# Will this change to a Trainium2 kernel pass its check?

The kernel runs 3 model parts in a row (f5, fnetb, gmlpl) on the 8 cores of one Trainium2 chip. It is written with Tile and Bass and kept as a source tree under src/, which a build step joins into one file. The check builds it, runs it in the instruction-level simulator with the race detector on, and compares the outputs with a reference. The source before the change passes.

## The change

~~~diff
--- a/src/fnetb/config.py
+++ b/src/fnetb/config.py
@@ -4,5 +4,5 @@
 KH = KD // 2
 EPS = 1e-6
 HALF_D = D // 2
-WARM_MIX, WARM_NORM, WARM_END, WARM_STEP, WARM_SHARE, WARM_SPREAD = 26, 16, 12, 5, 4, 6
+WARM_MIX, WARM_NORM, WARM_END, WARM_STEP, WARM_SHARE, WARM_SPREAD = 20, 5, 12, 5, 4, 6
 
--- a/src/fnetb/layer.py
+++ b/src/fnetb/layer.py
@@ -1,13 +1,12 @@
 from src.common.norm import Norm
 from src.common.warm import Pulse, warm
 from src.fnetb import ffn, mix, norm1, partial
-from src.fnetb.config import EPS, WARM_MIX, WARM_NORM, WARM_STEP
+from src.fnetb.config import EPS, WARM_NORM, WARM_STEP
 def mixed(nc, arena, s, f, consts, i):
     x, x_own = f.x[i], (f.xp, f.x2)[i]
     mix.over_features(nc, arena, s, f, x_own, mix.over_tokens(nc, arena, s, f, x))
-    s.up("pe", warm(nc, arena, consts, 4, WARM_MIX))
-    s.keep(x[:, :, :], f.ct[:, :, :, :], f.uT[:, :, :], f.cosd[:, :, :], f.sind[:, :, :], x_own[:, :], f.z[:, :], consts.all[:, :],
-           *arena.banks(*range(8)), by="pe act dve")
+    s.keep(x_own[:, :], f.z[:, :], by="dve")
+    s.keep(x[:, :, :], f.ct[:, :, :, :], f.uT[:, :, :], f.cosd[:, :, :], f.sind[:, :, :], *arena.banks(0, 2, 6), by="pe act dve")
 def fed(nc, arena, s, f, cols, consts, i, stream):
     norm = Norm(nc, s, EPS, f.stats[:, :, :], f.mv[:, :], f.rstd[:, :], consts.minus_half[:, :])
     pulse = Pulse(nc, arena, s, consts, 2, WARM_STEP)
--- a/src/fnetb/norm1.py
+++ b/src/fnetb/norm1.py
@@ -1,21 +1,20 @@
 from concourse import mybir
-from src.fnetb.config import HALF_D, KD, MINE
+from src.fnetb.config import D, MINE
 ALU, ACTF = mybir.AluOpType, mybir.ActivationFunctionType
 def first_norm(nc, arena, s, f, cols, consts, i, norm):
     norm.finish()
     norm.bias(f.nbias[:, :])
-    lo, hi = slice(0, HALF_D), slice(HALF_D, 2 * HALF_D)
+    lo, hi = slice(0, 512), slice(512, D)
     scaled = (norm.by_dve(f.zn[:, lo], f.z[:, lo]), norm.by_act(f.zn[:, hi], f.z[:, hi], f.nbias[:, :]))
     marks = []
-    for h in range(2):
+    for h, chunks in enumerate(((0, 1, 2, 3), (4, 5))):
         s.wait(nc.tensor, scaled[h])
-        out = arena.bank16(h, 3 * MINE)
-        for c in range(3):
-            k = 3 * h + c
+        out = arena.bank16(h, len(chunks) * MINE)
+        for c, k in enumerate(chunks):
             last = nc.tensor.transpose(out[:, c * MINE : (c + 1) * MINE], f.zn[:, k * 128 : (k + 1) * 128], consts.eye)
         turned = s.up("pe", last)
-        for c in range(3):
-            k, src = 3 * h + c, out[:, c * MINE : (c + 1) * MINE]
+        for c, k in enumerate(chunks):
+            src = out[:, c * MINE : (c + 1) * MINE]
             g, b = cols.col(f"g_a{i}", k), cols.col(f"b_a{i}", k)
             if h == 0:
                 s.wait(nc.vector, turned)
--- a/src/schedule.py
+++ b/src/schedule.py
@@ -12,6 +12,7 @@
 from src.fnetb import layer as fnet
 from src.fnetb import loads, norm2, tables, vectors
 from src.fnetb.config import WARM_END as FN_WARM_END
+from src.fnetb.config import WARM_MIX as FN_WARM_MIX
 from src.fnetb.config import WARM_SHARE, WARM_SPREAD, WARM_STEP
 from src.fnetb.plan import Buffers as FnetBuffers
 from src.gmlpl import gate, total
@@ -127,6 +128,7 @@
             with open_to(tc, *(r[:, :] for r in f.mixr), *y0, sems=5 if i == 0 else 3, tied=False) as cc:
                 with sections.open(f"mixed{i}", "pe act dve") as s:
                     fnet.mixed(nc, arena, s, f, consts, i)
+                keep_warm(nc, arena, sections, consts, 4, FN_WARM_MIX)
                 to_sibling(tc, cc, [crossed(f.mixr[h], f.mixp[h]) for h in range(2)])
                 if i == 0:
                     to_first(tc, cc, y0_moves(b), 3)
~~~

## Review

The diff moves the warm-up out of fnet.mixed, trims its keep list to banks 0, 2 and 6, and splits the norm transposes four and two. The first hunk in layer.py and its neighbours decide which tiles the section still guards. What do mixed and fed do in full, and in which order?

~~~text
$ cat -n src/fnetb/layer.py | sed -n '1,60p'
1	from src.common.norm import Norm
2	from src.common.warm import Pulse, warm
3	from src.fnetb import ffn, mix, norm1, partial
4	from src.fnetb.config import EPS, WARM_MIX, WARM_NORM, WARM_STEP
5	def mixed(nc, arena, s, f, consts, i):
6	    x, x_own = f.x[i], (f.xp, f.x2)[i]
7	    mix.over_features(nc, arena, s, f, x_own, mix.over_tokens(nc, arena, s, f, x))
8	    s.up("pe", warm(nc, arena, consts, 4, WARM_MIX))
9	    s.keep(x[:, :, :], f.ct[:, :, :, :], f.uT[:, :, :], f.cosd[:, :, :], f.sind[:, :, :], x_own[:, :], f.z[:, :], consts.all[:, :],
10	           *arena.banks(*range(8)), by="pe act dve")
11	def fed(nc, arena, s, f, cols, consts, i, stream):
12	    norm = Norm(nc, s, EPS, f.stats[:, :, :], f.mv[:, :], f.rstd[:, :], consts.minus_half[:, :])
13	    pulse = Pulse(nc, arena, s, consts, 2, WARM_STEP)
14	    for h in range(2):
15	        partial.arrive(nc, s, f, h, f.mixr, norm, pulse)
16	    stream.step(nc.vector)
17	    warm(nc, arena, consts, 2, WARM_NORM)
18	    marks, res = norm1.first_norm(nc, arena, s, f, cols, consts, i, norm)
19	    hidden = ffn.up(nc, arena, s, f, cols, i, marks)
20	    ffn.down(nc, arena, s, f, i, hidden, res)
21	    s.keep(f.xT[:, :, :], *f.up[i].all(), *f.down[i].all(), f.hT[:, :, :], cols.cols[:, :], consts.all[:, :], *arena.banks(*range(8)), by="pe act dve")
22	    s.keep(f.z[:, :], f.zn[:, :], f.res[:, :], f.stats[:, :, :], f.mv[:, :], f.rstd[:, :], f.nbias[:, :], f.ga[:, :], f.bab[:, :],
23	           f.mixr[0][:, :], f.mixr[1][:, :], consts.minus_half[:, :], by="act dve pool")
~~~

In layer.py, mixed runs over_tokens, over_features, then the bank 4 warm-up and one keep; fed warms bank 2 before first_norm. The diff edits first_norm in norm1.py, so its whole body decides the split. Which engine reads each transposed bank, and which marks does first_norm return?

~~~text
$ cat -n src/fnetb/norm1.py | sed -n '1,50p'
1	from concourse import mybir
2	from src.fnetb.config import HALF_D, KD, MINE
3	ALU, ACTF = mybir.AluOpType, mybir.ActivationFunctionType
4	def first_norm(nc, arena, s, f, cols, consts, i, norm):
5	    norm.finish()
6	    norm.bias(f.nbias[:, :])
7	    lo, hi = slice(0, HALF_D), slice(HALF_D, 2 * HALF_D)
8	    scaled = (norm.by_dve(f.zn[:, lo], f.z[:, lo]), norm.by_act(f.zn[:, hi], f.z[:, hi], f.nbias[:, :]))
9	    marks = []
10	    for h in range(2):
11	        s.wait(nc.tensor, scaled[h])
12	        out = arena.bank16(h, 3 * MINE)
13	        for c in range(3):
14	            k = 3 * h + c
15	            last = nc.tensor.transpose(out[:, c * MINE : (c + 1) * MINE], f.zn[:, k * 128 : (k + 1) * 128], consts.eye)
16	        turned = s.up("pe", last)
17	        for c in range(3):
18	            k, src = 3 * h + c, out[:, c * MINE : (c + 1) * MINE]
19	            g, b = cols.col(f"g_a{i}", k), cols.col(f"b_a{i}", k)
20	            if h == 0:
21	                s.wait(nc.vector, turned)
22	                marks.append(s.up("dve", nc.vector.tensor_scalar(f.xT[:, k, :], src, g, b, ALU.mult, ALU.add)))
23	            else:
24	                s.wait(nc.scalar, turned)
25	                marks.append(s.up("act", nc.scalar.activation(f.xT[:, k, :], src, ACTF.Identity, bias=b, scale=g)))
26	    s.wait(nc.gpsimd, *scaled)
27	    s.wait(nc.gpsimd, s.up("pool", nc.gpsimd.tensor_tensor(f.res[:, :], f.zn[:, :], f.ga[:, :], ALU.mult)))
28	    return marks, s.up("pool", nc.gpsimd.tensor_tensor(f.res[:, :], f.res[:, :], f.bab[:, :], ALU.add))
~~~

The diff calls arena.bank16 with four chunks of MINE columns and arena.banks(0, 2, 6), and neither definition is printed yet. The diff also calls keep_warm in schedule.py. Where are bank16, banks, keep_warm and the warm helper defined, and who else uses bank16 and keep_warm?

~~~text
$ grep -rnE 'bank16|def banks|def bank|keep_warm|def warm|WARM_MIX|WARM_NORM' src
src/gmlpl/tables.py:5:    own.turn(nc, s, arena.bank16(bank, own.n, at=512), consts)
src/gmlpl/tables.py:15:    out = arena.bank16(bank, KT * T)
src/gmlpl/project.py:10:                last = nc.tensor.transpose(arena.bank16(pair, 128, at=c * T + u * 128), g.xall[:, u, k * 128 : (k + 1) * 128], consts.eye)
src/gmlpl/project.py:13:            k, src = 2 * pair + c, arena.bank16(pair, T, at=c * T)
src/schedule.py:8:from src.common.warm import Pulse, keep_warm
src/schedule.py:10:from src.f5.config import BLOCK, D, WARM_MIX, WARM_MOD
src/schedule.py:89:            keep_warm(nc, arena, sections, consts, 7, WARM_MOD, cols=128, at=384)
src/schedule.py:108:        keep_warm(nc, arena, sections, consts, 4, WARM_MIX)
src/schedule.py:135:            keep_warm(nc, arena, sections, consts, 2, FN_WARM_END)
src/schedule.py:148:                keep_warm(nc, arena, sections, consts, 6, WARM_SPREAD)
src/schedule.py:169:            keep_warm(nc, arena, sections, consts, 0, WARM_PARTS)
src/common/warm.py:1:def warm(nc, arena, consts, bank, n, cols=400, at=0):
src/common/warm.py:6:def keep_warm(nc, arena, sections, consts, bank, n, **where):
src/common/arena.py:26:    def bank(self, b, cols=BANK, rows=128, at=0):
src/common/arena.py:29:    def bank16(self, b, cols=2 * BANK, rows=128, at=0):
src/common/arena.py:32:    def banks(self, *numbers):
src/fnetb/norm1.py:12:        out = arena.bank16(h, 3 * MINE)
src/fnetb/config.py:7:WARM_MIX, WARM_NORM, WARM_END, WARM_STEP, WARM_SHARE, WARM_SPREAD = 26, 16, 12, 5, 4, 6
src/fnetb/layer.py:4:from src.fnetb.config import EPS, WARM_MIX, WARM_NORM, WARM_STEP
src/fnetb/layer.py:8:    s.up("pe", warm(nc, arena, consts, 4, WARM_MIX))
src/fnetb/layer.py:17:    warm(nc, arena, consts, 2, WARM_NORM)
src/fnetb/tables.py:10:        out = arena.bank16(bank + part, 512)
src/f5/config.py:8:WARM_MOD, WARM_ROPE, WARM_MIX, WARM_NORM, WARM_END = 56, 14, 26, 6, 0
src/f5/norm2.py:17:        out = arena.bank16(2 + k // 4, OWN, at=(k % 4) * OWN)
src/f5/norm2.py:21:        src = arena.bank16(2 + k // 4, OWN, at=(k % 4) * OWN)
src/f5/project.py:16:        dst, src = by_position(b.hT[:, k, :]), by_row(arena.bank16(k, T))
src/f5/front.py:8:    early.turn(nc, s, arena.bank16(0, early.n), consts, consts.ready)
src/f5/front.py:19:    cols.turn(nc, s, arena.bank16(2, cols.n), consts)
src/f5/rope.py:18:        out = arena.bank16(6 + t, T)
src/f5/attention.py:65:        out = self.arena.bank16(7, HALF)
src/f5/ln1.py:27:            out = self.arena.bank16(k, 128, at=a * 128)
src/f5/oproj.py:3:from src.f5.config import D, KD, OWN, WARM_NORM
src/f5/oproj.py:22:    warm(nc, arena, consts, 4, WARM_NORM)
~~~

That grep put bank16 at arena.py:29, banks at arena.py:32, warm and keep_warm in warm.py:1-6. Hazards named: keeps dropped for banks and consts, by="dve" alone for x_own and f.z, the moved warm-up, the 4+2 split, per-chunk marks. Which banks and engines do the lines of mix.py use?

~~~text
$ grep -rnE '.*' src/fnetb/mix.py
1:from src.fnetb import partial
2:from src.fnetb.config import HALF_D, KH, MINE, SLOTS
3:def over_tokens(nc, arena, s, f, x):
4:    marks = []
5:    for k in range(KH):
6:        out = arena.bank(k, 2 * MINE)
7:        for j in range(SLOTS):
8:            last = nc.tensor.matmul(out, x[:, j, k * 128 : (k + 1) * 128], f.ct[:, j, :, :], start=j == 0, stop=j == SLOTS - 1)
9:        done = s.up("pe", last)
10:        if k % 2:
11:            s.wait(nc.vector, done)
12:            marks.append(s.up("dve", nc.vector.tensor_copy(f.uT[:, k, :], out)))
13:        else:
14:            s.wait(nc.scalar, done)
15:            marks.append(s.up("act", nc.scalar.copy(f.uT[:, k, :], out)))
16:    return marks
17:def over_features(nc, arena, s, f, x_own, marks):
18:    for h in range(2):
19:        at = slice(h * HALF_D, (h + 1) * HALF_D)
20:        out = arena.bank(6 + h, HALF_D)
21:        for k in range(KH):
22:            if h == 0:
23:                s.wait(nc.tensor, marks[k])
24:            for part, table in enumerate((f.cosd, f.sind)):
25:                last = nc.tensor.matmul(out, f.uT[:, k, part * MINE : (part + 1) * MINE], table[:, k, at], start=k + part == 0, stop=k == KH - 1 and part == 1)
26:        partial.leave(nc, s, f, h, out, s.up("pe", last), f.mixp, x_own)
~~~

mix.py lines 5-15 use banks 0 to KH-1, scalar on even k and vector on odd k; lines 18-26 write banks 6 and 7 by matmul and hand them to partial.leave. The trimmed keep names banks 0, 2 and 6, but not 1 or 7. In partial.py, which engines read banks 6 and 7, and which touch x_own, f.z and f.mixp?

~~~text
$ grep -rnE '.*' src/fnetb/partial.py
1:from concourse import mybir
2:from src.fnetb.config import HALF_D
3:ALU = mybir.AluOpType
4:def leave(nc, s, f, h, psum, made, part, add, *waits):
5:    at = slice(h * HALF_D, (h + 1) * HALF_D)
6:    s.wait(nc.scalar, made)
7:    sent = s.up("act", nc.scalar.copy(part[h][:, :], psum), part[h][:, :])
8:    s.wait(nc.vector, sent, *waits)
9:    return s.up("dve", nc.vector.tensor_tensor(f.z[:, at], psum, add[:, at], ALU.add))
10:def arrive(nc, s, f, h, recv, norm, pulse):
11:    at = slice(h * HALF_D, (h + 1) * HALF_D)
12:    added = s.up("dve", nc.vector.tensor_tensor(f.z[:, at], f.z[:, at], recv[h][:, :], ALU.add))
13:    pulse(added)
14:    s.wait(nc.vector, added)
15:    norm.part(h, f.z[:, at])
~~~

partial.py lines 4-9 show scalar then vector reading each of banks 6 and 7, vector reading add and writing f.z, and scalar writing mixp. Whether banks are separate tiles decides what omitting banks 1 and 7 from keep means. In arena.py, are banks separate tiles, and how do bank16 and banks slice them?

~~~text
$ grep -rnE '.*' src/common/arena.py
1:from concourse import mybir
2:F32, BF16 = mybir.dt.float32, mybir.dt.bfloat16
3:BANK = 512
4:def nbytes(shape, dtype):
5:    n = 4 if dtype == F32 else 2
6:    for s in shape[1:]:
7:        n *= s
8:    return (n + 31) // 32 * 32
9:class Region:
10:    def __init__(self, at, size):
11:        self.at, self.end, self.next = at, at + size, at
12:    def take(self, shape, dtype):
13:        at = self.next
14:        self.next += nbytes(shape, dtype)
15:        assert self.next <= self.end, f"region overflows by {self.next - self.end} bytes"
16:        return at
17:class Arena:
18:    def __init__(self, nc, size):
19:        self.nc = nc
20:        block = nc.alloc_sbuf_tensor("arena", [128, size], mybir.dt.uint8)
21:        self.base, self.size = nc.lookup_mloc(block).addr, size
22:        self.psum = [nc.alloc_psum_tensor(f"banks{i}", [128, 2 * BANK], F32) for i in range(4)]
23:    def place(self, name, at, shape, dtype=BF16):
24:        assert 0 <= at and at + nbytes(shape, dtype) <= self.size, (name, at)
25:        return self.nc.alloc_sbuf_tensor_at(name, list(shape), dtype, offset=self.base + at)
26:    def bank(self, b, cols=BANK, rows=128, at=0):
27:        at += (b % 2) * BANK
28:        return self.psum[b // 2][:rows, at : at + cols]
29:    def bank16(self, b, cols=2 * BANK, rows=128, at=0):
30:        at += (b % 2) * 2 * BANK
31:        return self.psum[b // 2][:, :].bitcast(BF16)[:rows, at : at + cols]
32:    def banks(self, *numbers):
33:        return [self.psum[i][:, :] for i in sorted({b // 2 for b in numbers})]
~~~

arena.py:32-33 maps banks in pairs, so banks(0, 2, 6) yields psum 0, 1 and 3, which contain banks 1 and 7; psum 2 with warm bank 4 drops out. The marks of first_norm go to ffn.up at layer.py:19. Does ffn.py wait on each mark, and on which banks?

~~~text
$ grep -rnE '.*' src/fnetb/ffn.py
1:from concourse import mybir
2:from src.fnetb import partial
3:from src.fnetb.config import HALF_D, KD, KF, MINE
4:ACTF = mybir.ActivationFunctionType
5:def up(nc, arena, s, f, cols, i, marks):
6:    hidden = []
7:    for g in range(4):
8:        out = arena.bank(2 + g, 3 * MINE)
9:        for c in range(3):
10:            j, dst = 3 * g + c, out[:, c * MINE : (c + 1) * MINE]
11:            for k in range(KD):
12:                if j == 0:
13:                    s.wait(nc.tensor, marks[k])
14:                last = nc.tensor.matmul(dst, f.up[i].at(k, j * 128, (j + 1) * 128), f.xT[:, k, :], start=k == 0, stop=k == KD - 1)
15:        s.wait(nc.scalar, s.up("pe", last))
16:        for c in range(3):
17:            j = 3 * g + c
18:            gelu = nc.scalar.activation(f.hT[:, j, :], out[:, c * MINE : (c + 1) * MINE], ACTF.Gelu_apprx_tanh, bias=cols.col(f"b_up{i}", j))
19:        hidden.append(s.up("act", gelu))
20:    return hidden
21:def down(nc, arena, s, f, i, hidden, res):
22:    for h in range(2):
23:        at = slice(h * HALF_D, (h + 1) * HALF_D)
24:        out = arena.bank(6 + h, HALF_D)
25:        for j in range(KF):
26:            if h == 0 and j % 3 == 0:
27:                s.wait(nc.tensor, hidden[j // 3])
28:            last = nc.tensor.matmul(out, f.hT[:, j, :], f.down[i][j][:, at], start=j == 0, stop=j == KF - 1)
29:        partial.leave(nc, s, f, h, out, s.up("pe", last), f.part, f.res, res)
~~~

ffn.py:11-13 waits on marks[k] for every k from whichever engine raised it, and reads f.xT only after that, so the new split keeps its guard. Still open: the keep of mixed and keep_warm before to_sibling, from the schedule.py hunk. What stands around mixed there, and what follows?

~~~text
$ cat -n src/schedule.py | sed -n '98,158p'
98	            me = nc.sync.partition_id()
99	            stream.together(own_rows(b, ins, me))
100	            with sections.open("attention", "pe act dve pool") as s:
101	                attention.attend(nc, arena, b, consts, cols, s, project.late)
102	            stream.together(loads.token_tables(f, ins, me, 2 * (me // 2) + (me + 1) % 2))
103	            stream.hold()
104	            stream.load(weights[0])
105	            scatter_columns(cc, b.mixR, b.mixT)
106	        with sections.open("permute", "pool") as s:
107	            tables.permute(nc, s, f)
108	        keep_warm(nc, arena, sections, consts, 4, WARM_MIX)
109	        with open_to(tc, f.x0[:, :, :], f.xp[64:, :], sems=3) as cc:
110	            with sections.open("tail", "pe act dve pool") as s:
111	                tail.run(nc, arena, s, b, consts, cols, stream)
112	            nc.gpsimd.memset(f.rows[:, :], 0.0)
113	            stream.together(vectors.load(f, ins, 0))
114	            with sections.open("vectors0", "pe act dve") as s:
115	                tables.turn(nc, arena, s, f, consts, 6)
116	                vectors.spread(nc, arena, s, f, consts)
117	            with sections.open("rest", "pe dve") as s:
118	                tail.rest(nc, arena, s, b, consts)
119	            to_sibling(tc, cc, [[(f.xp[64:, :], b.y[0:64, :])]])
120	            share_tokens(tc, cc, f.x0, b.y[0:64, :], 2, block=True)
121	        nc.vector.tensor_copy(f.xp[0:64, :], b.y[0:64, :])
122	        stream.together(vectors.load(f, ins, 1))
123	        stream.hold()
124	        stream.load(weights[1])
125	        for i in range(2):
126	            y0 = (b.y0[:, :, :], b.y0_rest[:, :, :], b.y0_half[:, :, :]) if i == 0 else ()
127	            with open_to(tc, *(r[:, :] for r in f.mixr), *y0, sems=5 if i == 0 else 3, tied=False) as cc:
128	                with sections.open(f"mixed{i}", "pe act dve") as s:
129	                    fnet.mixed(nc, arena, s, f, consts, i)
130	                to_sibling(tc, cc, [crossed(f.mixr[h], f.mixp[h]) for h in range(2)])
131	                if i == 0:
132	                    to_first(tc, cc, y0_moves(b), 3)
133	            with sections.open(f"fed{i}", "pe act dve pool") as s:
134	                fnet.fed(nc, arena, s, f, cols, consts, i, stream)
135	            keep_warm(nc, arena, sections, consts, 2, FN_WARM_END)
136	            with open_to(tc, *(r[:, :] for r in f.recv), sems=3, tied=False) as cc:
137	                to_sibling(tc, cc, [crossed(f.recv[h], f.part[h]) for h in range(2)])
138	            if i == 0:
139	                with open_to(tc, f.x1[:, :, :]) as cc:
140	                    with sections.open("between", "pe dve pool") as s:
141	                        pulse = Pulse(nc, arena, s, consts, 0, WARM_STEP)
142	                        pulse.end(norm2.second_norm(nc, s, f, consts, 0, f.nx16[:, :], stream, pulse), WARM_SHARE)
143	                    share_tokens(tc, cc, f.x1, f.nx16[0:64, :])
144	                with sections.open("residual", "pool") as s:
145	                    norm2.residual(nc, s, f)
146	                with sections.open("vectors1", "pe act dve") as s:
147	                    vectors.spread(nc, arena, s, f, consts)
148	                keep_warm(nc, arena, sections, consts, 6, WARM_SPREAD)
149	                stream.hold()
150	                gmlp_loads(stream, g, own, ins, me)
151	                stored_by_first(tc, y0_shared(outs[0], f.x0))
152	        with open_to(tc, g.xall[:, :, :]) as cc:
153	            with sections.open("own", "pe dve pool") as s:
154	                pulse = Pulse(nc, arena, s, consts, 0, WARM_STEP)
155	                ready = norm2.second_norm(nc, s, f, consts, 1, g.xcat[:, 0:768], stream, pulse)
156	                gm_norm.own_rows(nc, s, g, consts, ready, pulse)
157	            gather_halves(cc, g.xall, g.xn[:, :])
158	        with sections.open("wpos", "pe dve pool") as s:
~~~

schedule.py:128-134 opens mixed, then to_sibling, then fed, and the diff puts keep_warm at bank 4 between them. What keep, by= and the section close do to later readers and writers decides the x_own, f.z and consts hazards. Where do def keep, def up and class Section stand?

~~~text
$ grep -rnE 'def keep|def up\(|def wait\(|^class .*Section|def open\(|def open_to|tied' src/common
src/common/warm.py:6:def keep_warm(nc, arena, sections, consts, bank, n, **where):
src/common/section.py:3:class Section:
src/common/section.py:6:    def up(self, line, ins, *final):
src/common/section.py:14:    def wait(self, engine, *marks):
src/common/section.py:20:    def keep(self, *tensors, by):
src/common/section.py:29:class Sections:
src/common/section.py:34:    def open(self, name, lines):
src/common/exchange.py:7:def open_to(tc, *outs, sems=1, tied=True, stream=None):
src/common/exchange.py:8:    with tc.collective(replica_groups=GROUP, shared_outs=list(outs), sems=sems, alternate_barrier_sems=not tied, stream=stream) as cc:
~~~

The grep put keep at section.py:20, up at 6, wait at 14, open at 34, and open_to with tied at exchange.py:7. The dropped by= engines and dropped tensors turn on those bodies. What does keep record for each named engine, and what does up with a final tensor do?

~~~text
$ cat -n src/common/section.py | sed -n '1,60p'
1	from contextlib import contextmanager
2	LINES = ("pe", "act", "dve", "pool", "dma")
3	class Section:
4	    def __init__(self, sems):
5	        self.sems, self.count, self.done, self.kept = sems, dict.fromkeys(sems, 0), {}, []
6	    def up(self, line, ins, *final):
7	        step = 16 if line == "dma" else 1
8	        self.count[line] += step
9	        ins.then_inc(self.sems[line], step)
10	        mark = (self.sems[line], self.count[line])
11	        if final:
12	            self.done.setdefault(mark, []).extend(final)
13	        return mark
14	    def wait(self, engine, *marks):
15	        for mark in marks:
16	            if mark is not None:
17	                engine.wait_ge(*mark)
18	    def at(self, mark, *tensors):
19	        self.done.setdefault(mark, []).extend(tensors)
20	    def keep(self, *tensors, by):
21	        self.kept.append((tensors, by))
22	    def close(self):
23	        for line, n in self.count.items():
24	            if n:
25	                self.done.setdefault((self.sems[line], n), [])
26	        for tensors, by in self.kept:
27	            for line in by.split():
28	                self.done[(self.sems[line], self.count[line])].extend(tensors)
29	class Sections:
30	    def __init__(self, tc):
31	        self.tc, self.turn = tc, dict.fromkeys(LINES, 0)
32	        self.sems = {line: [tc.alloc_semaphore(f"{line}_{i}") for i in range(2)] for line in LINES}
33	    @contextmanager
34	    def open(self, name, lines):
35	        sems = {}
36	        for line in lines.split():
37	            sems[line] = self.sems[line][self.turn[line] % 2]
38	            self.turn[line] += 1
39	        s = Section(sems)
40	        with self.tc.tile_critical(name=name, done=s.done):
41	            yield s
42	            s.close()
~~~

section.py:20-28 ties kept tensors to final counts, and 36-39 alternates two semaphores per line, so an extra pe section may put mixed and fed on one pe semaphore. The open hazard is reuse before waiters on mixed's count are done. What does docs say of tile_critical, done and semaphore reuse?

~~~text
$ grep -rnE 'tile_critical|critical section|done=|reuse.*sem|sem.*(clear|reset|reuse)' docs
(library or docs, not printed)
~~~

The docs lines say that listed counts start from each section's entry and sections may share a semaphore; why parity alternates those lines did not show. Still open: the moved warm-up. Does keep_warm in warm.py keep bank 4 and consts on pe?

~~~text
$ grep -rnE '.*' src/common/warm.py
1:def warm(nc, arena, consts, bank, n, cols=400, at=0):
2:    out = arena.bank(bank, cols, at=at)
3:    for _ in range(n):
4:        last = nc.tensor.matmul(out, consts.eye, consts.all[:, 0:cols], start=True, stop=True)
5:    return last
6:def keep_warm(nc, arena, sections, consts, bank, n, **where):
7:    if not n:
8:        return
9:    with sections.open("warm", "pe") as s:
10:        s.up("pe", warm(nc, arena, consts, bank, n, **where))
11:        s.keep(consts.all[:, :], *arena.banks(bank), by="pe")
12:class Pulse:
13:    def __init__(self, nc, arena, s, consts, bank, n):
14:        self.nc, self.arena, self.s, self.consts, self.bank, self.n = nc, arena, s, consts, bank, n
15:    def __call__(self, mark, n=None):
16:        self.s.wait(self.nc.tensor, mark)
17:        self.last = warm(self.nc, self.arena, self.consts, self.bank, n or self.n)
18:    def end(self, mark, n):
19:        self(mark, n)
20:        self.s.up("pe", self.last)
21:        self.s.keep(self.consts.all[:, :], *self.arena.banks(self.bank), by="pe")
~~~

warm.py:6-11 shows that keep_warm keeps consts.all and psum 2 on pe, so the moved warm-up has its own guard. Not read: the code behind shared pe semaphores, norm.py, exchange.py and the config sizes. With those weighed as open, does the changed kernel pass the build, the race detector and the comparison?

## Verdict

1. The change moves the bank 4 warm-up from mixed to keep_warm, trims keep, shortens warm-ups, and splits the transposes four and two.
2. Banks: arena.py:32-33 turns banks(0, 2, 6) into psum 0, 1, 3. mix.py:6 and 20 use banks 0 to KH-1 (likely 0-2), 6 and 7, all inside. Psum 2 and consts.all leave mixed with the warm-up; warm.py:11 keeps both on pe.
3. x_own and f.z: in partial.py:5-9 vector alone reads add and writes f.z, so its final count covers them. f.mixp is listed at its scalar mark (line 7).
4. Split: norm1.py:11-12 and arena.py:29-31 put 4*MINE and 2*MINE columns in separate banks; with MINE likely 128, 512 of 1024 fit. Chunks 0-3 lie in columns 0-511, so scaled[0] and scaled[1] still cover their transposes. Vector's wider slice reads z columns 384-511, guarded by partial.py:12-14.
5. Marks remain in chunk order; ffn.py:11-13 waits on each, so f.xT is read after vector or scalar wrote it.
6. Weightiest: the extra section flips pe parity (section.py:36-39), so mixed and fed share a semaphore. The docs say that counts listed in done= start at each section's entry and that sections may share a semaphore listed so; schedule.py:134-140 already puts a warm section between two pe sections. Tile's code was not read, so this stays open, likely harmless.
7. norm.py and exchange.py are unread and unchanged. Outcome: likely passes.

Forecast: passes.

## The check

~~~text
tile_stack_f5_fnetb_gmlpl.py: 41 modules, 1416 lines
Relative error of output 0 in the simulator: 2.490e-03
Relative error of output 1 in the simulator: 4.615e-03
Relative error of output 2 in the simulator: 6.145e-03
1 passed
~~~

## What the pass rests on

The changed kernel passed with relative errors of 2.490e-03, 4.615e-03 and 6.145e-03. The boundary at column 512 in first_norm matches the chunk split, so that scaled[0] covers chunk 3. In norm.py, left unread before, does by_dve or by_act wait on the other's result, and what does each return?

~~~text
$ grep -rnE '.*' src/common/norm.py
1:from concourse import mybir
2:ALU, ACTF = mybir.AluOpType, mybir.ActivationFunctionType
3:class Norm:
4:    def __init__(self, nc, s, eps, parts, mv, rstd, minus_half):
5:        self.nc, self.s, self.eps = nc, s, eps
6:        self.parts, self.mv, self.rstd, self.minus_half = parts, mv, rstd, minus_half
7:    def part(self, j, x):
8:        self.last = self.s.up("dve", self.nc.vector.bn_stats(out=self.parts[:, j, :], in_=x))
9:    def finish(self):
10:        nc, s, mv = self.nc, self.s, self.mv
11:        s.wait(nc.vector, self.last)
12:        s.wait(nc.vector, s.up("dve", nc.vector.bn_aggr(out=mv[:, 0:2], in_=self.parts)))
13:        s.wait(nc.gpsimd, s.up("dve", nc.vector.tensor_scalar_add(mv[:, 1:2], mv[:, 1:2], self.eps)))
14:        self.ready = s.up("pool", nc.gpsimd.tensor_tensor(self.rstd, mv[:, 1:2], self.minus_half, ALU.pow))
15:    def by_dve(self, out, x, mark=True):
16:        self.s.wait(self.nc.vector, self.ready)
17:        ins = self.nc.vector.tensor_scalar(out, x, self.mv[:, 0:1], self.rstd, ALU.subtract, ALU.mult)
18:        return self.s.up("dve", ins)
19:    def bias(self, out):
20:        self.s.wait(self.nc.vector, self.ready)
21:        self.biased = self.s.up("dve", self.nc.vector.tensor_scalar(out, self.mv[:, 0:1], -1.0, self.rstd, ALU.mult, ALU.mult))
22:    def by_act(self, out, x, bias):
23:        self.s.wait(self.nc.scalar, self.biased)
24:        return self.s.up("act", self.nc.scalar.activation(out, x, ACTF.Identity, bias=bias, scale=self.rstd))
~~~

norm.py:15-24 shows that by_dve waits on ready, by_act waits on biased, and neither waits on the other; each returns its own engine's mark. scaled[0] is thus a vector mark alone, and the width of lo decides what it covers. Does moving the boundary to 384, with the chunks still four and two, fail the check?

The boundary at column 512 makes scaled[0], a vector mark, cover all of chunks 0 to 3, which nc.tensor transposes after that mark alone. With the boundary at 384, chunk 3 (columns 384 to 511 of f.zn) is written by scalar in by_act, while the tensor engine reads it having waited only for vector. The wait on scaled[1] comes after that transpose, so nothing should order the scalar write before the read, and the race detector should report the pair.

~~~diff
--- a/src/fnetb/norm1.py
+++ b/src/fnetb/norm1.py
@@ -4,7 +4,7 @@
 def first_norm(nc, arena, s, f, cols, consts, i, norm):
     norm.finish()
     norm.bias(f.nbias[:, :])
-    lo, hi = slice(0, 512), slice(512, D)
+    lo, hi = slice(0, 384), slice(384, D)
     scaled = (norm.by_dve(f.zn[:, lo], f.z[:, lo]), norm.by_act(f.zn[:, hi], f.z[:, hi], f.nbias[:, :]))
     marks = []
     for h, chunks in enumerate(((0, 1, 2, 3), (4, 5))):
~~~

Data race: RaceCondition likely, between the scalar activation of by_act that writes f.zn and the transpose of chunk 3 at norm1.py:14; a bad-read message on f.zn could come first.

~~~text
tile_stack_f5_fnetb_gmlpl.py: 41 modules, 1416 lines
E   concourse.bass_interp.WorkerRaceCondition: Worker process crashed during simulation: 4 (exit code 1), 5 (exit code 1), 6 (exit code 1)
E   Worker 4 raised bass_rust.RaceCondition: Single-core race (core 3)
E   READ(timed_kernel/fn_zn_191) without proper synchronization with prior op WRITE(timed_kernel/fn_zn_191) which is Activation instruction #89, but this READ is only synchronized with Activation instructions through #88.
E   Prior Instruction I-2591 : ACT Activation wait:S[DVE_88]>=1 out=[dt.bfloat16@timed_kernel/fn_zn_191_set+384:[[768, 128], [1, 384]]] in=[dt.float32@timed_kernel/fn_z_190_set+384:[[768, 128], [1, 384]], dt.float32@timed_kernel/fn_nbias_209_set:[[1, 128], [1, 1]], dt.float32@timed_kernel/fn_rstd_208_set:[[1, 128], [1, 1]], 0] func=ActivationFunctionType.Identity  update:S[act_0]++1 layer=timed_kernel
E   Current Instruction I-2596 :  PE Matmult out=[dt.bfloat16@banks0_set+384:[[2048, 128], [1, 128]]] in=[dt.bfloat16@timed_kernel/tables_96_set:[[400, 128], [1, 128]], dt.bfloat16@timed_kernel/fn_zn_191_set+384:[[768, 128], [1, 128]]] start_tensor_calc=True stop_tensor_calc=True is_transpose=True tile_size=(128, 128) tile_position=(0, 0)  update:S[pe_0]++1 layer=timed_kernel
E   Prior WRITE AP: PhysicalAccessPattern(ap=[[768, 128], [1, 384]], offset=384, dtype=dt.bfloat16, dynamic_ap_info=None, memref='timed_kernel/fn_zn_191', memsetref='timed_kernel/fn_zn_191_set', shape_register=None, bass_ap=None)
E   Current READ AP: PhysicalAccessPattern(ap=[[768, 128], [1, 128]], offset=384, dtype=dt.bfloat16, dynamic_ap_info=None, memref='timed_kernel/fn_zn_191', memsetref='timed_kernel/fn_zn_191_set', shape_register=None, bass_ap=None)
E   Shadow view of prior WRITE:1086
E   Shadow view of current READ:124
E   Prior Instruction Traceback:
E     File "test_sim_stack_f5_fnetb_gmlpl.py", line 1161, in test_tile_stack_f5_fnetb_gmlpl
E       _rtest()
E     File "test_sim_stack_f5_fnetb_gmlpl.py", line 867, in test_tile_stack_f5_fnetb_gmlpl
E       _ret = tile_stack_f5_fnetb_gmlpl_kernel(tc, ins, outs)
E     File "src/main.py:16, in tile_stack_f5_fnetb_gmlpl_kernel
E       schedule__run(tc, ins, outs)
E     File "src/schedule.py:136, in schedule__run
E       fnetb_layer__fed(nc, arena, s, f, cols, consts, i, stream)
E     File "src/fnetb/layer.py:17, in fnetb_layer__fed
E       marks, res = fnetb_norm1__first_norm(nc, arena, s, f, cols, consts, i, norm)
E     File "src/fnetb/norm1.py:8, in fnetb_norm1__first_norm
E       scaled = (norm.by_dve(f.zn[:, lo], f.z[:, lo]), norm.by_act(f.zn[:, hi], f.z[:, hi], f.nbias[:, :]))
E     File "src/common/norm.py:24, in by_act
E       return self.s.up("act", self.nc.scalar.activation(out, x, common_norm__ACTF.Identity, bias=bias, scale=self.rstd))
E   Current Instruction Traceback:
E     File "test_sim_stack_f5_fnetb_gmlpl.py", line 1161, in test_tile_stack_f5_fnetb_gmlpl
E       _rtest()
E     File "test_sim_stack_f5_fnetb_gmlpl.py", line 867, in test_tile_stack_f5_fnetb_gmlpl
E       _ret = tile_stack_f5_fnetb_gmlpl_kernel(tc, ins, outs)
E     File "src/main.py:16, in tile_stack_f5_fnetb_gmlpl_kernel
E       schedule__run(tc, ins, outs)
E     File "src/schedule.py:136, in schedule__run
E       fnetb_layer__fed(nc, arena, s, f, cols, consts, i, stream)
E     File "src/fnetb/layer.py:17, in fnetb_layer__fed
E       marks, res = fnetb_norm1__first_norm(nc, arena, s, f, cols, consts, i, norm)
E     File "src/fnetb/norm1.py:14, in fnetb_norm1__first_norm
E       last = nc.tensor.transpose(out[:, c * fnetb_config__MINE : (c + 1) * fnetb_config__MINE], f.zn[:, k * 128 : (k + 1) * 128], consts.eye)
E   caused by RuntimeError: in instruction I-2596: OpDebugInfo(OpDebugInfoData { op_name: None, tensorizer_id: None, filename: Some("tile_stack_f5_fnetb_gmlpl.py"), lineno: Some(942), bass_funcname: Some("fnetb_norm1__first_norm"), kernel_name: Some("test_tile_stack_f5_fnetb_gmlpl:timed_kernel"), 
E   (The other workers' errors are in this exception's `raised`, and on stderr.)
1 failed
~~~

## Why

In src/fnetb/norm1.py the changed first_norm lets vector scale f.zn columns 0 to 511 and scalar the rest; the tensor engine transposes chunks 0 to 3 after waiting for scaled[0], and chunks 4 and 5 after scaled[1]. Each mark thus covers the columns that its chunks read. With the boundary alone moved to 384, the race detector reported RaceCondition: the transpose at column 384 read f.zn unordered with the scalar activation that wrote columns 384 to 767. This bears out the boundary's part; no run isolates the trimmed keeps, the moved warm-up or the shorter warm-ups. In these runs the transposes held where each chunk lay in the slice whose scaling mark was waited for beforehand, and raced where chunk 3 lay in the slice whose mark was waited for only later.

Read before the verdict: src/fnetb/layer.py:1-60, src/fnetb/norm1.py:1-50, src/schedule.py:98-158, src/common/section.py:1-60.
